# Will this change to a Trainium2 kernel pass its check?

The kernel runs 3 model parts in a row (internvit, dcn, santa) on the 8 cores of one Trainium2 chip. It is written with Tile and Bass and kept as a source tree under src/, which a build step joins into one file. The check builds it, runs it in the instruction-level simulator with the race detector on, and compares the outputs with a reference. The source before the change passes.

## The change

~~~diff
--- a/src/internvit/feed.py
+++ b/src/internvit/feed.py
@@ -4,16 +4,15 @@
 class Up:
     def __init__(self, k, f, m, half):
         self.k, self.f, self.m, self.done, self.out = k, f, m, {}, {}
-        self.h = getattr(m, "h" + half)
+        self.h = [m.hA[:].unsqueeze(1), m.hA1[:].unsqueeze(1)] if half == "A" else [m.hB[:]]
         self.banks = [k.arena.pp[g // 2][:, g % 2, :].rearrange("p (m q) -> p m q", m=4) for g in range(4)]
-    def part(self, g, side=None):
-        k, f = self.k, self.f
+    def part(self, g, i=0):
+        k, f, h, n = self.k, self.f, self.h[i], 128 // len(self.h)
         w = [k.stream.view(f"up{g // 2 * 2 + i}") for i in range(2)]
-        bank, h = self.banks[g].rearrange("p m (s q) -> p m s q", s=2), self.h
-        sides = slice(0, 2) if side is None else slice(side, side + 1)
-        for i in range(4):
-            c = (g % 2 * 4 + i) * P
-            ins = accumulate(k, bank[:, i, sides, :], ((w[j // 4][:, j % 4, c : c + P], h[:, sides, j, :]) for j in range(cfg.KB)))
+        for b in range(4):
+            c = (g % 2 * 4 + b) * P
+            out = self.banks[g][:, b, n * i : n * i + n]
+            ins = accumulate(k, out, ((w[j // 4][:, j % 4, c : c + P], h[:, :, j, :]) for j in range(cfg.KB)))
         self.done[g] = f.pe.tick(ins)
     def gelu(self, g):
         f, nc = self.f, self.k.nc
--- a/src/internvit/mlp.py
+++ b/src/internvit/mlp.py
@@ -16,28 +16,29 @@
         for g in range(4):
             up.part(g, 1)
             up.gelu(g)
-            if g == 1:
+            if g == 2:
                 o = b.project(pp[3][:, 0, :].rearrange("p (k q) -> p k q", k=8))
                 f.finish(o, v.gotB, k.stream.slot("wo0"), k.stream.slot("wo1"))
                 b.residual()
                 f.sp.wait(o, b.x2m)
                 beside(f)
-            if g == 2:
-                b.mean()
-                b.center()
         nc.scalar.preload_act_table_set(LOG_EXP)
+        down(k, f, m, pp[2], up.out, range(2))
+        b.mean()
+        b.center()
+        down(k, f, m, pp[2], up.out, range(2, 5))
         b.variance()
         b.finish()
         b.carry()
         fold(f)
         nc.scalar.preload_act_table_set(GELU)
-        f.finish(up.done[3], m.hA, *(k.stream.slot(f"up{j}") for j in range(4)))
+        f.finish(up.done[3], m.hA, m.hA1, *(k.stream.slot(f"up{j}") for j in range(4)))
         f.finish(b.rsm, pp[3], k.c.eps6)
         f.finish(b.sqm, m.xhB)
         f.finish(b.varied, m.xhB, m.sqB, m.rsB, k.c.ones)
         f.finish(b.carried, m.rsB, m.cB, m.x2B, v.xb, m.db)
         f.finish(up.out[3], pp[0], pp[1])
-        done = down(k, f, m, pp[2], up.out)
+        done = down(k, f, m, pp[2], None, range(5, 16))
         share_a(k, f, m, pp[2], done, b.carried)
         f.finish(done, m.hid, *(k.stream.slot(f"down{j}") for j in range(4)))
 def second_up(k, m):
--- a/src/internvit/norm2.py
+++ b/src/internvit/norm2.py
@@ -9,6 +9,7 @@
         self.got = getattr(v, "got" + name)
         for n in ("x2", "c", "xh", "sq", "rs", "h", "s"):
             setattr(self, "t" + n if n in "hs" else n, getattr(m, n + name))
+        self.own = self.th[:] if name == "A" else self.th[:, 0]
     def wide(self, name):
         return wide(self.k.late.block(cfg.N + name, cfg.KB), cfg.OWN)
     def project(self, bank, blocks=range(cfg.KB)):
@@ -45,7 +46,7 @@
         f.dve.wait(self.rsm, self.cg)
         t = f.dve.tick(nc.vector.tensor_mul(self.c[:], self.c[:], self.rs[:].unsqueeze(1).broadcast_to([P, cfg.KB, cfg.OWN])))
         f.dve.wait(t)
-        self.h = f.dve.tick(nc.vector.tensor_add(self.th[:, 0], self.c[:], self.wide("b_m")))
+        self.h = f.dve.tick(nc.vector.tensor_add(self.own, self.c[:], self.wide("b_m")))
         f.finish(self.h, self.th)
     def carry(self):
         f, nc = self.f, self.k.nc
--- a/src/internvit/plan.py
+++ b/src/internvit/plan.py
@@ -39,7 +39,8 @@
     "beat": ([1], F32, 76128),
 }
 MLP = {
-    "hA": ([2, 8, 64], BF16, 79872),
+    "hA": ([8, 64], BF16, 79872),
+    "hA1": ([8, 64], BF16, 80896),
     "xhA": ([8, 64], BF16, 49152),
     "xhB": ([8, 64], BF16, 82944),
     "sqA": ([8, 64], BF16, 50176),
--- a/src/schedule.py
+++ b/src/schedule.py
@@ -29,7 +29,7 @@
     enter.to_owners(line, v.mixa, v.gotA)
     line.settle()
     half_b.run(k, v, m, att)
-    line.to_sibling(m.hA[:, 1], m.hA[:, 0])
+    line.to_sibling(m.hA1[:], m.hA[:])
     enter.to_owners(line, v.mixb, v.gotB)
     line.settle()
     vmlp.first(k, v, m, lambda f: weights.fold(k, f), lambda f: small_loads(k, f, d, s))
--- a/src/setup.py
+++ b/src/setup.py
@@ -30,5 +30,5 @@
     return v, m, d, s
 def arrivals(v, m, d, s):
     parts = [getattr(p, n) for n in ("yT", "x1all", "d2got", "stall", "h2all") for p in d.parts]
-    return [v.srall, v.gotA, v.gotB, *(getattr(m, n + h) for n in "hg" for h in "AB"), *parts, s.st3all, s.yall, *s.every0.values(), *s.every1.values(), s.got0, s.got1, *s.every2a, *s.every2b]
+    return [v.srall, v.gotA, v.gotB, m.hA1, m.hB, m.gA, m.gB, *parts, s.st3all, s.yall, *s.every0.values(), *s.every1.values(), s.got0, s.got1, *s.every2a, *s.every2b]
 
~~~

## Review

The diff reorders the down projection inside the first MLP, splits hA into two tiles and narrows the waits. This read from the mlp.py hunk is to find out how the callers of down and up.part stand before the change, and whether down accepts a range of blocks.

~~~text
$ cat -n src/internvit/mlp.py | sed -n '1,80p'
1	from src.dcn.parts import COLUMNS as PARTS
2	from src.internvit import config as cfg
3	from src.internvit.feed import Up, down
4	from src.internvit.norm2 import Half
5	from src.common.types import ACT, ALU, GELU, LOG_EXP, wide
6	def first(k, v, m, fold, beside):
7	    nc, pp = k.nc, k.arena.pp
8	    k.pid = nc.vector.partition_id()
9	    with k.flows.section("vit_mlp_a") as f:
10	        k.stream.behind_sends(f, "sd0")
11	        nc.scalar.preload_act_table_set(GELU)
12	        b = Half(k, f, v, m, "B", pp[3][:, 1, 0:128], f.dve)
13	        up = Up(k, f, m, "A")
14	        for g in range(4):
15	            up.part(g, 0)
16	        for g in range(4):
17	            up.part(g, 1)
18	            up.gelu(g)
19	            if g == 1:
20	                o = b.project(pp[3][:, 0, :].rearrange("p (k q) -> p k q", k=8))
21	                f.finish(o, v.gotB, k.stream.slot("wo0"), k.stream.slot("wo1"))
22	                b.residual()
23	                f.sp.wait(o, b.x2m)
24	                beside(f)
25	            if g == 2:
26	                b.mean()
27	                b.center()
28	        nc.scalar.preload_act_table_set(LOG_EXP)
29	        b.variance()
30	        b.finish()
31	        b.carry()
32	        fold(f)
33	        nc.scalar.preload_act_table_set(GELU)
34	        f.finish(up.done[3], m.hA, *(k.stream.slot(f"up{j}") for j in range(4)))
35	        f.finish(b.rsm, pp[3], k.c.eps6)
36	        f.finish(b.sqm, m.xhB)
37	        f.finish(b.varied, m.xhB, m.sqB, m.rsB, k.c.ones)
38	        f.finish(b.carried, m.rsB, m.cB, m.x2B, v.xb, m.db)
39	        f.finish(up.out[3], pp[0], pp[1])
40	        done = down(k, f, m, pp[2], up.out)
41	        share_a(k, f, m, pp[2], done, b.carried)
42	        f.finish(done, m.hid, *(k.stream.slot(f"down{j}") for j in range(4)))
43	def second_up(k, m):
44	    pp = k.arena.pp
45	    with k.flows.section("vit_up_b") as f:
46	        up = Up(k, f, m, "B")
47	        for g in range(4):
48	            up.part(g)
49	            up.gelu(g)
50	        f.finish(down(k, f, m, pp[3], up.out, range(3)), pp[3], k.stream.slot("down0"))
51	        f.finish(up.done[3], m.hB, *(k.stream.slot(f"up{j}") for j in range(4)))
52	        f.finish(up.out[3], m.hid, k.late.cols, pp[0], pp[1])
53	def share_a(k, f, m, pair, done, carried):
54	    nc = k.nc
55	    out = pair[:].rearrange("p b (m q) -> p (b m) q", m=4)
56	    ls = wide(k.late.block(cfg.N + "ls_m", cfg.KB), cfg.OWN)
57	    c, x2, s = m.cA, m.x2A, m.sA
58	    f.dve.wait(done, carried)
59	    sent = f.dve.tick(nc.vector.tensor_mul(s[:], out[:, :, 64:128], ls))
60	    f.finish(sent, s)
61	    t = f.dve.tick(nc.vector.tensor_mul(c[:], out[:, :, 0:64], ls))
62	    f.dve.wait(t)
63	    o = f.dve.tick(nc.vector.tensor_add(c[:], c[:], x2[:]))
64	    f.finish(o, c, x2, pair, k.late.cols)
65	    return sent
66	def share_b(k, f, m, pair, done):
67	    nc, dve, act = k.nc, [], []
68	    f.dve.wait(done)
69	    f.act.wait(done)
70	    for bank in (0, 1):
71	        mine, his = slice(4 * bank, 4 * bank + 4), range(4 - 4 * bank, 8 - 4 * bank)
72	        out = [pair[:, i, :].rearrange("p (m q) -> p m q", m=4) for i in (bank, 1 - bank)]
73	        f.dve.wait(*act)
74	        ls = wide(k.late.block(cfg.N + "ls_m", cfg.KB)[:, mine], cfg.OWN)
75	        dve.append(f.dve.tick(nc.vector.tensor_mul(m.cB[:, mine, :], out[0][:, :, 0:64], ls)))
76	        f.act.wait(*dve[:bank])
77	        for i, j in enumerate(his):
78	            ins = nc.scalar.activation(m.sB[:, j, :], out[1][:, i, 64:128], ACT.Identity, scale=k.late.col(cfg.N + "ls_m", j))
79	        act.append(f.act.tick(ins))
80	    f.finish(dve[1], m.cB, pair, k.late.cols)
~~~

Those lines show first calling down once with up.out after b.carry, and second_up already passing range(3), so down takes a range. This read of src/internvit/feed.py, imported at mlp.py line 3, asks how down uses its start and stop flags, its bank layout and its waits.

~~~text
$ cat -n src/internvit/feed.py | sed -n '1,60p'
1	from src.internvit import config as cfg
2	from src.common.pe import accumulate
3	from src.common.types import ACT, P
4	class Up:
5	    def __init__(self, k, f, m, half):
6	        self.k, self.f, self.m, self.done, self.out = k, f, m, {}, {}
7	        self.h = getattr(m, "h" + half)
8	        self.banks = [k.arena.pp[g // 2][:, g % 2, :].rearrange("p (m q) -> p m q", m=4) for g in range(4)]
9	    def part(self, g, side=None):
10	        k, f = self.k, self.f
11	        w = [k.stream.view(f"up{g // 2 * 2 + i}") for i in range(2)]
12	        bank, h = self.banks[g].rearrange("p m (s q) -> p m s q", s=2), self.h
13	        sides = slice(0, 2) if side is None else slice(side, side + 1)
14	        for i in range(4):
15	            c = (g % 2 * 4 + i) * P
16	            ins = accumulate(k, bank[:, i, sides, :], ((w[j // 4][:, j % 4, c : c + P], h[:, sides, j, :]) for j in range(cfg.KB)))
17	        self.done[g] = f.pe.tick(ins)
18	    def gelu(self, g):
19	        f, nc = self.f, self.k.nc
20	        f.act.wait(self.done[g])
21	        for i in range(4):
22	            ins = nc.scalar.activation(self.m.hid[:, 4 * g + i, :], self.banks[g][:, i, :], ACT.Gelu_apprx_tanh, bias=self.k.late.col(cfg.N + "b_up", 4 * g + i))
23	        self.out[g] = f.act.tick(ins)
24	def down(k, f, m, pair, hid, blocks=range(16)):
25	    nc = k.nc
26	    out = pair[:].rearrange("p b (m q) -> p (b m) q", m=4)
27	    for j in blocks:
28	        w = k.stream.view(f"down{j // 4}")
29	        if hid:
30	            f.pe.wait(hid[j // 4])
31	        for i in range(8):
32	            ins = nc.tensor.matmul(out[:, i, :], w[:, j % 4, i * P : (i + 1) * P], m.hid[:, j, :], start=j == 0 and i % 4 == 0, stop=j == 15, skip_group_check=True)
33	    return f.pe.tick(ins)
~~~

feed.py lines 24-33 show down starts a bank at j 0, stops at j 15, and waits for hid[j // 4] only when hid is given, so the change's call with None for blocks 5 to 15 drops the direct PE wait on up.out[2] and up.out[3] (hazard 1: m.hid). Further hazards: pp[2] in fold, slots of the stream, split hA, shapes in part. Which PE waits does Half in norm2.py, named in the diff, put between the calls of down?

~~~text
$ cat -n src/internvit/norm2.py | sed -n '1,75p'
1	from src.internvit import config as cfg
2	from src.common.norm import center, column_sums, inverse_root
3	from src.common.pe import accumulate
4	from src.common.types import ALU, P, wide
5	class Half:
6	    def __init__(self, k, f, v, m, name, stats, helper):
7	        self.k, self.f, self.v, self.m, self.stats, self.helper = k, f, v, m, stats, helper
8	        self.s = slice(0, 64) if name == "A" else slice(64, 128)
9	        self.got = getattr(v, "got" + name)
10	        for n in ("x2", "c", "xh", "sq", "rs", "h", "s"):
11	            setattr(self, "t" + n if n in "hs" else n, getattr(m, n + name))
12	    def wide(self, name):
13	        return wide(self.k.late.block(cfg.N + name, cfg.KB), cfg.OWN)
14	    def project(self, bank, blocks=range(cfg.KB)):
15	        f, k = self.f, self.k
16	        w = [k.stream.view("wo0"), k.stream.view("wo1")]
17	        for i, m in enumerate(blocks):
18	            ins = accumulate(k, bank[:, i, :], ((w[j // 4][:, j % 4, m * P : (m + 1) * P], self.got[:, j, :]) for j in range(cfg.KB)))
19	        self.projected, self.bank = f.pe.tick(ins), bank
20	        return self.projected
21	    def residual(self, blocks=range(cfg.KB)):
22	        f, nc, v = self.f, self.k.nc, self.v
23	        f.dve.wait(self.projected)
24	        for i, m in enumerate(blocks):
25	            ins = nc.vector.scalar_tensor_tensor(self.x2[:, m, :], self.bank[:, i, :], self.k.late.col(cfg.N + "ls_a", m), v.xb[:, m, self.s], ALU.mult, ALU.add)
26	        self.x2m = f.dve.tick(ins)
27	        self.helper.wait(self.x2m)
28	        copy = nc.scalar.copy if self.helper is f.act else self.helper.eng.tensor_copy
29	        b = slice(blocks[0], blocks[-1] + 1)
30	        self.xhm = self.helper.tick(copy(self.xh[:, b, :], self.x2[:, b, :]))
31	    def mean(self):
32	        self.summed = column_sums(self.k, self.f, self.stats[:, 0:64], self.xh, self.xhm)
33	    def center(self):
34	        f, nc = self.f, self.k.nc
35	        self.cm, self.sqm = center(self.k, f, self.c, self.x2, self.stats[:, 0:64], cfg.D, self.sq, self.helper, self.summed, self.x2m)
36	        f.dve.wait(self.sqm)
37	        self.cg = f.dve.tick(nc.vector.tensor_mul(self.c[:], self.c[:], self.wide("g_m")))
38	    def variance(self, beside=None):
39	        self.varied = column_sums(self.k, self.f, self.stats[:, 64:128], self.sq, self.sqm)
40	        if beside:
41	            beside()
42	        self.rsm = inverse_root(self.k, self.f, self.rs[:], self.stats[:, 64:128], self.k.c.eps6, self.varied, 1.0 / cfg.D)
43	    def finish(self):
44	        f, nc = self.f, self.k.nc
45	        f.dve.wait(self.rsm, self.cg)
46	        t = f.dve.tick(nc.vector.tensor_mul(self.c[:], self.c[:], self.rs[:].unsqueeze(1).broadcast_to([P, cfg.KB, cfg.OWN])))
47	        f.dve.wait(t)
48	        self.h = f.dve.tick(nc.vector.tensor_add(self.th[:, 0], self.c[:], self.wide("b_m")))
49	        f.finish(self.h, self.th)
50	    def carry(self):
51	        f, nc = self.f, self.k.nc
52	        f.dve.wait(self.cm, self.xhm)
53	        self.carried = f.dve.tick(nc.vector.tensor_add(self.x2[:], self.x2[:], wide(self.m.db[:], cfg.OWN)))
~~~

In norm2.py lines 31-42 the PE work of mean and variance is handed xhm and sqm, and line 36 has DVE wait on sqm; nothing there names up.out. Hazard 1 stays open, as fold sits between too. This grep, from fold at mlp.py line 32 and the schedule.py hunk, asks where fold, Flow's wait and finish, the stream slots and the split tiles are defined and used.

~~~text
$ grep -rnE 'def (fold|column_sums|inverse_root|accumulate|center|small_loads|to_sibling|to_owners|section|finish|wait|tick|view|slot|behind_sends|settle|arrivals|live|preload)\b|\bh[AB]\b|arrivals\(|"hid"|m\.hid' src
src/internvit/norm2.py:33:    def center(self):
src/internvit/norm2.py:43:    def finish(self):
src/internvit/feed.py:22:            ins = nc.scalar.activation(self.m.hid[:, 4 * g + i, :], self.banks[g][:, i, :], ACT.Gelu_apprx_tanh, bias=self.k.late.col(cfg.N + "b_up", 4 * g + i))
src/internvit/feed.py:32:            ins = nc.tensor.matmul(out[:, i, :], w[:, j % 4, i * P : (i + 1) * P], m.hid[:, j, :], start=j == 0 and i % 4 == 0, stop=j == 15, skip_group_check=True)
src/internvit/mlp.py:34:        f.finish(up.done[3], m.hA, *(k.stream.slot(f"up{j}") for j in range(4)))
src/internvit/mlp.py:42:        f.finish(done, m.hid, *(k.stream.slot(f"down{j}") for j in range(4)))
src/internvit/mlp.py:51:        f.finish(up.done[3], m.hB, *(k.stream.slot(f"up{j}") for j in range(4)))
src/internvit/mlp.py:52:        f.finish(up.out[3], m.hid, k.late.cols, pp[0], pp[1])
src/internvit/plan.py:42:    "hA": ([2, 8, 64], BF16, 79872),
src/internvit/plan.py:55:    "hid": ([16, 128], BF16, 51200),
src/internvit/plan.py:63:    "hB": ([2, 8, 64], BF16, 67584),
src/internvit/enter.py:4:def to_owners(line, mix, got):
src/schedule.py:16:    pp, tiles = k.arena.pp, arrivals(v, m, d, s)
src/schedule.py:32:    line.to_sibling(m.hA[:, 1], m.hA[:, 0])
src/schedule.py:36:    line.to_sibling(m.hB[:, 1], m.hB[:, 0])
src/schedule.py:68:def small_loads(k, f, d, s):
src/dcn/cross0.py:69:        f.finish(down(k, f, m, pp[3], None, range(3, 6)), m.hid, pp[3], k.stream.slot("down0"), k.stream.slot("down1"))
src/dcn/weights.py:3:def fold(k, f):
src/dcn/cross1.py:68:        f.finish(done, m.hid, pp[3], k.stream.slot("down1"), k.stream.slot("down2"))
src/dcn/cross1.py:80:        f.finish(done, m.hid, k.stream.slot("down3"))
src/common/norm.py:13:def inverse_root(k, f, rs, var, eps, ready, scale=1.0):
src/common/norm.py:19:def column_sums(k, f, out, x, ready):
src/common/norm.py:22:def center(k, f, c, x, sums, width, sq, helper, *ready):
src/common/flow.py:7:    def tick(self, ins):
src/common/flow.py:11:    def wait(self, *marks):
src/common/flow.py:25:    def finish(self, mark, *tensors):
src/common/flow.py:39:    def section(self, name):
src/common/stream.py:11:    def slot(self, key):
src/common/stream.py:13:    def view(self, key, part=0):
src/common/stream.py:28:    def behind_sends(self, flow, upto):
src/common/exchange.py:19:    def settle(self, group=None):
src/common/exchange.py:42:    def to_sibling(self, out, mine):
src/common/pe.py:2:def accumulate(k, out, terms, **flags):
src/setup.py:31:def arrivals(v, m, d, s):
src/santa/plan.py:10:    "hid": ([8, 192], BF16, 77824),
~~~

The grep places fold at src/dcn/weights.py line 3 and wait, finish and section in src/common/flow.py lines 7-39; cross0.py line 69 also passes None for hid, in another section. This read of weights.py, following fold, asks whether fold puts a PE wait on ACT behind up.out[2] and up.out[3], and which PSUM banks it writes while pp[2] would hold partial sums.

~~~text
$ cat -n src/dcn/weights.py | sed -n '1,50p'
1	from src.dcn import config as cfg
2	from src.common.types import ALU, P
3	def fold(k, f):
4	    nc = k.nc
5	    for key in ("c0", "d1"):
6	        w = k.stream.view(key)
7	        k.stream.ready(f.dve, key)
8	        m = f.dve.tick(nc.vector.tensor_add(w[:, 0:8, :], w[:, 0:8, :], w[:, 8:16, :]))
9	        f.finish(m, k.stream.slot(key))
10	def load_columns(k, f, d):
11	    f.finish(k.tail.load(f, f.sp, k.sems.tail), d.pk2)
12	def load_rows(k, f, d, *more):
13	    rows = [(t[:], k.ins[cfg.N + n][:]) for t, n in ((d.gn, "g_n"), (d.bn, "b_n"), (d.bd3, "b_d3"))]
14	    for t, row in (*rows, *more):
15	        mark = f.load(f.sp, k.sems.rows, t, row.partition_broadcast(P))
16	    f.finish(mark, d.gn, d.bn, d.bd3)
17	    return mark
18	def columns(k, f, d, psum):
19	    nc = k.nc
20	    m = k.tail.turn(f, None, psum, f.dve)
21	    f.dve.wait(m)
22	    return f.dve.tick(nc.vector.tensor_scalar(d.bc0[:], k.tail.block(cfg.N + "b_c0", 2), 1.0, None, ALU.add))
~~~

Lines 3-9 of weights.py show fold issuing vector adds and slot finishes, with no PE wait, no PSUM bank and no up.out; so fold does not close hazard 1 and does not touch pp[2]. This read of src/common/flow.py, where the grep put wait and finish, asks whether wait is the sole barrier, whether an engine remembers it, and what finish does in program order.

~~~text
$ cat -n src/common/flow.py | sed -n '1,70p'
1	from contextlib import contextmanager
2	ENGINES = ("pe", "act", "dve", "pool", "sp")
3	SETS = 3
4	class Lane:
5	    def __init__(self, eng, sem, section):
6	        self.eng, self.sem, self.section, self.n, self.seen = eng, sem, section, 0, {}
7	    def tick(self, ins):
8	        ins.then_inc(self.sem, 1)
9	        self.n += 1
10	        return (self.sem, self.n, self.section)
11	    def wait(self, *marks):
12	        for mark in marks:
13	            if mark is not None and mark[2] == self.section and self.seen.get(id(mark[0]), 0) < mark[1]:
14	                self.seen[id(mark[0])] = mark[1]
15	                self.eng.wait_ge(mark[0], mark[1])
16	class Flow:
17	    def __init__(self, done, lanes, section):
18	        self.done, self.lanes, self.section, self.loads = done, lanes, section, {}
19	        for name, lane in lanes.items():
20	            setattr(self, name, lane)
21	    def load(self, lane, sem, out, in_):
22	        lane.eng.dma_start(out=out, in_=in_).then_inc(sem, 16)
23	        self.loads[sem] = self.loads.get(sem, 0) + 16
24	        return (sem, self.loads[sem], self.section)
25	    def finish(self, mark, *tensors):
26	        self.done.setdefault(mark[:2], []).extend(t[:] for t in tensors)
27	    def end(self, *tensors, lanes=ENGINES):
28	        for name in lanes:
29	            if self.lanes[name].n:
30	                self.finish((self.lanes[name].sem, self.lanes[name].n), *tensors)
31	class Flows:
32	    def __init__(self, tc):
33	        nc = tc.nc
34	        self.tc, self.count = tc, 0
35	        self.engines = dict(pe=nc.tensor, act=nc.scalar, dve=nc.vector, pool=nc.gpsimd, sp=nc.sync)
36	        shared = dict(pool=tc.alloc_semaphore("pool"), sp=None)
37	        self.sems = [shared | {e: tc.alloc_semaphore(f"{e}{i}") for e in ENGINES[:3]} for i in range(SETS)]
38	    @contextmanager
39	    def section(self, name):
40	        sems = self.sems[self.count % SETS]
41	        self.count += 1
42	        done = {}
43	        flow = Flow(done, {e: Lane(self.engines[e], sems[e], self.count) for e in ENGINES}, self.count)
44	        with self.tc.tile_critical(name=name, done=done):
45	            yield flow
46	            for lane in flow.lanes.values():
47	                if lane.n:
48	                    done.setdefault((lane.sem, lane.n), [])
49	            for sem, n in flow.loads.items():
50	                done.setdefault((sem, n), [])
~~~

flow.py lines 11-15 make a PE wait exist where a mark of the same section with a higher count is passed to it, and finish at lines 25-26 records a mark without a wait; so mlp.py line 39 does not guard m.hid. This read of src/common/norm.py, found by the grep at lines 13-22, asks whether column_sums, center or inverse_root make PE wait on ACT, or on a DVE or other step behind gelu of groups 2 and 3.

~~~text
$ cat -n src/common/norm.py | sed -n '1,50p'
1	from src.common.pe import accumulate
2	from src.common.types import ACT, ALU, P
3	def statistics(k, f, st, x, n, *ready):
4	    f.dve.wait(*ready)
5	    width = x.shape[1] // n
6	    for i in range(n):
7	        ins = k.nc.vector.bn_stats(st[:, i, :], x[:, i * width : (i + 1) * width])
8	    return f.dve.tick(ins)
9	def aggregate(k, f, mv, parts):
10	    for out, part in zip(mv, parts, strict=True):
11	        ins = k.nc.vector.bn_aggr(out, part)
12	    return f.dve.tick(ins)
13	def inverse_root(k, f, rs, var, eps, ready, scale=1.0):
14	    nc = k.nc
15	    f.act.wait(ready)
16	    m = f.act.tick(nc.scalar.activation(rs, var, ACT.Ln, bias=eps[:], scale=scale))
17	    f.act.wait(m)
18	    return f.act.tick(nc.scalar.activation(rs, rs, ACT.Exp, scale=-0.5))
19	def column_sums(k, f, out, x, ready):
20	    f.pe.wait(ready)
21	    return f.pe.tick(accumulate(k, out, ((k.c.ones[:], x[:, j, :]) for j in range(x.shape[1]))))
22	def center(k, f, c, x, sums, width, sq, helper, *ready):
23	    nc, n = k.nc, x.shape[1]
24	    f.dve.wait(*ready)
25	    bc = sums.unsqueeze(1).broadcast_to([P, n, sums.shape[1]])
26	    cm = f.dve.tick(nc.vector.scalar_tensor_tensor(c[:], bc, -1.0 / width, x[:], ALU.mult, ALU.add))
27	    helper.wait(cm)
28	    if helper is f.act:
29	        return cm, f.act.tick(nc.scalar.activation(sq[:], c[:], ACT.Square))
30	    return cm, helper.tick(helper.eng.tensor_tensor(sq[:], c[:], c[:], ALU.mult))
~~~

norm.py lines 13-30 show column_sums waiting on PE only for the mark it is given, and center with the DVE helper of mlp.py line 12 ticking DVE; no ACT mark reaches PE there, so hazard 1 is still unguarded so far. This read of src/common/stream.py, placed by the grep at lines 11-28, asks whether view adds a PE wait and whether an early view of down0 or down1 can block (hazard 2, deadlock).

~~~text
$ cat -n src/common/stream.py | sed -n '1,60p'
1	class Stream:
2	    def __init__(self, tc, arena):
3	        self.arena = arena
4	        self.sems = [tc.alloc_semaphore(f"slot_{i}") for i in range(len(arena.ring))]
5	        self.keys, self.loads, self.slots, self.marks = [], {}, {}, {}
6	        self.next = 0
7	    def plan(self, loads, slots):
8	        for (key, parts), slot in zip(loads, slots, strict=True):
9	            self.keys.append(key)
10	            self.loads[key], self.slots[key] = parts, slot
11	    def slot(self, key):
12	        return self.arena.ring[self.slots[key]]
13	    def view(self, key, part=0):
14	        at = 0
15	        for i, (_, (a, b)) in enumerate(self.loads[key]):
16	            if i == part:
17	                return self.slot(key)[:, at : at + a * b].rearrange("p (a b) -> p a b", a=a)
18	            at += a * b
19	    def issue(self, flow, upto, credit=None):
20	        flow.sp.wait(credit)
21	        last = self.keys.index(upto)
22	        while self.next <= last:
23	            key = self.keys[self.next]
24	            for part, (src, _) in enumerate(self.loads[key]):
25	                self.marks[key] = flow.load(flow.sp, self.sems[self.slots[key]], self.view(key, part), src)
26	            flow.finish(self.marks[key], self.slot(key))
27	            self.next += 1
28	    def behind_sends(self, flow, upto):
29	        m = flow.pool.tick(flow.pool.eng.memset(self.beat[:], 0.0))
30	        flow.finish(m, self.beat)
31	        self.issue(flow, upto, m)
32	    def ready(self, lane, key):
33	        lane.wait(self.marks[key])
~~~

stream.py lines 13-18 show view adding no wait, and at lines 32-33 ready waits on the lane that its caller gives, so an earlier down0 or down1 view adds no wait of its own; hazard 2 looks unlikely in this section, and view guards nothing of hid. This read of schedule.py from the diff's hunk asks what small_loads (line 68) makes PE or ACT wait on, and whether to_sibling of hA at line 32 is settled before vmlp.first (hazard 3).

~~~text
$ cat -n src/schedule.py | sed -n '12,78p'
12	from src.setup import arrivals, setup
13	SEMS = 30
14	def run(k):
15	    v, m, d, s = setup(k)
16	    pp, tiles = k.arena.pp, arrivals(v, m, d, s)
17	    att = Attend(k, v, (pp[0], pp[3]), [pp[2][:, i, :] for i in range(2)], [pp[1][:, i, :] for i in range(2)])
18	    ln1.padding(k, v)
19	    consts.make(k)
20	    with k.x.line(SEMS, [t[:] for t in tiles]) as line:
21	        internvit(k, line, v, m, d, s, att)
22	        dcn(k, line, m, d, s)
23	        tokens(k, line, m, d, s)
24	def internvit(k, line, v, m, d, s, att):
25	    ln1.statistics(k, v, lambda f, *ready: qkv.prepare(k, f, v, *ready))
26	    line.gather((v.srall[0 : ln1.ROWS], v.sr[0 : ln1.ROWS], "R p c -> S p R c"))
27	    ln1.own_rows(k, v)
28	    enter.run(k, v, att)
29	    enter.to_owners(line, v.mixa, v.gotA)
30	    line.settle()
31	    half_b.run(k, v, m, att)
32	    line.to_sibling(m.hA[:, 1], m.hA[:, 0])
33	    enter.to_owners(line, v.mixb, v.gotB)
34	    line.settle()
35	    vmlp.first(k, v, m, lambda f: weights.fold(k, f), lambda f: small_loads(k, f, d, s))
36	    line.to_sibling(m.hB[:, 1], m.hB[:, 0])
37	    line.settle()
38	    line.to_sibling(m.gA[:], m.sA[:])
39	    vmlp.second_up(k, m)
40	    vmlp.total_a(k, m)
41	    first, *rest = [(p.yT, getattr(m, "y0A" + p.name), "R p j q -> S p R j q") for p in d.parts]
42	    line.gather(first)
43	    line.gather(*rest)
44	def dcn(k, line, m, d, s):
45	    a, b, c = d.parts
46	    x1 = lambda p: line.gather((p.x1all, p.x1h, "R p m c -> S p R m c"))
47	    d2 = lambda p: (p.d2got, p.d2p, "R p s c -> s p R c")
48	    st = lambda p: (p.stall[0 : p.rows], p.st[0 : p.rows], "R p b c -> S p R b c")
49	    h2 = lambda p: (p.h2all, p.h2, "R p c -> S p R c")
50	    cross0.run(k, d, m)
51	    x1(a), line.swap(d2(a)), x1(c)
52	    cross1.run_a(k, d, m)
53	    line.gather(h2(a)), line.gather(st(a)), x1(b)
54	    finish.run_a(k, d, s)
55	    line.gather((s.st3all[0 : a.rows], d.st3[0 : a.rows], "R p b c -> S p R b c"))
56	    line.gather((s.yall, d.y1T, "R p m t -> S p R m t"))
57	    tokens_sent = line.keep_count()
58	    line.swap(d2(b), d2(c))
59	    others = cross1.others(k, d, m, s)
60	    line.to_sibling(m.gB[:], m.sB[:])
61	    line.settle(tokens_sent)
62	    with k.flows.section("santa_load") as f:
63	        k.stream.behind_sends(f, "sd3")
64	    vmlp.total_b(k, m)
65	    line.to_first(own_rows(s, m, "A"))
66	    smlp.run_up(k, s, *others)
67	    line.gather(*(tile(p) for tile in (st, h2) for p in (b, c)))
68	def small_loads(k, f, d, s):
69	    b_down = k.ins[santa.N + "b_down"]
70	    weights.load_columns(k, f, d)
71	    own = [(s.bd[:, P * i : P * i + P], b_down[bass.ds(k.spid * P + 1024 * i, P)]) for i in range(2)]
72	    f.finish(weights.load_rows(k, f, d, *own), s.bd)
73	def rows(s, p):
74	    every = s.every1[p.name]
75	    return lambda r: every[0 : p.rows, r], p.y1[0 : p.rows], every
76	def own_rows(s, m, half):
77	    every = s.every0[half]
78	    return lambda r: every[:, r], getattr(m, "y0r" + half)[:], every
~~~

schedule.py lines 68-72 show small_loads issuing loads and a finish, with load_rows on sp, so it gives PE no gelu mark; line 34 settles before vmlp.first at line 35. Hazard 4 is the diff's part, where a flat out meets h of two free axes. This grep of the library asks which checks matmul makes on the shapes of its output and moving operand.

~~~text
$ grep -rnE 'def matmul\(|(assert|if) .*(moving|rhs|ifmap).*(shape|size|free|ndim)|matmul.*(shape|size) (mismatch|must)' lib/concourse
(library or docs, not printed)
~~~

The grep pointed to lib/concourse/bass_primitives_rust.pyi line 720 for matmul and to no shape check of it; the other lines are in kernels/einsum.py and a numerics/pe.py helper. This read around line 720 of the stub asks whether its text demands equal axes or an equal count of elements, which decides hazard 4 for the flat out of second_up.

~~~text
$ cat -n lib/concourse/bass_primitives_rust.pyi | sed -n '715,774p'
(library or docs, not printed)
~~~

The stub at lines 720-731 gives signatures alone, so it does not settle hazard 4, the axes of out and h; it stays open. For hazard 3, this read of src/common/exchange.py, where the grep put settle and to_sibling at lines 19 and 42, asks whether the send keeps its source hA and the arriving hA1 ordered once hA is no longer in the arrivals of schedule.py line 16.

~~~text
$ cat -n src/common/exchange.py | sed -n '1,75p'
1	from collections import Counter
2	from contextlib import contextmanager
3	from concourse import mybir
4	from concourse.replica_groups import get_cc_xor_peer_info, get_hbm_peer
5	from src.common.types import CORES, GROUPS
6	class Group:
7	    def __init__(self, sem):
8	        self.sem, self.broadcasts, self.single, self.sources = sem, 0, Counter(), []
9	class Line:
10	    def __init__(self, tc, cc):
11	        self.tc, self.cc, self.used = tc, cc, 0
12	        self.keep_count()
13	    def _sem(self):
14	        self.used += 1
15	        return self.cc.sems[self.used - 1]
16	    def keep_count(self):
17	        before, self.sent = getattr(self, "sent", None), Group(self._sem())
18	        return before
19	    def settle(self, group=None):
20	        g = group or self.sent
21	        if g.single:
22	            for arm in self.tc.SwitchCoreId([mybir.EngineType.Pool], n=128):
23	                self.cc.wait_inc(g.sem, g.broadcasts + g.single[arm.logical], acquire_for_writing=g.sources, block_collective=True)
24	        else:
25	            self.cc.wait_inc(g.sem, g.broadcasts, acquire_for_writing=g.sources, block_collective=True)
26	        g.broadcasts, g.single, g.sources = 0, Counter(), []
27	    def _broadcast(self, items, kind):
28	        sem, g, total = self._sem(), self.sent, 0
29	        for out, mine, pattern in items:
30	            g.broadcasts += self.tc.nc.gpsimd.remote_dma_broadcast_local_sem_inc
31	            g.sources.append(mine[:])
32	            total += self.cc.remote_dma_broadcast_einops(out[:], mine[:], remote_sem=sem, local_sem=g.sem, **{kind: pattern})
33	        self.cc.wait_inc(sem, total, acquire=[out[:] for out, _, _ in items])
34	    def _single(self, arm, to, out, mine, sem):
35	        g = self.sent
36	        g.single[arm] += bin(to["dma_engine_mask"]).count("1")
37	        self.cc.remote_dma(out, mine, remote_sem=sem, local_sem=g.sem, **to)
38	    def gather(self, *items):
39	        self._broadcast(items, "repeat")
40	    def swap(self, *items):
41	        self._broadcast(items, "rearrange")
42	    def to_sibling(self, out, mine):
43	        sem = self._sem()
44	        self.sent.sources.append(mine)
45	        for arm in self.tc.SwitchCoreId([mybir.EngineType.Pool], n=128):
46	            peer = get_hbm_peer(arm.pa)
47	            to = dict(pid=peer.peer_pid, routing_id=peer.peer_routing_id, dma_engine_mask=peer.peer_dma_mask)
48	            self._single(arm.logical, to, out, mine, sem)
49	        self.cc.wait_inc(sem, 16, acquire=[out])
50	    def to_first(self, *items):
51	        sem = self._sem()
52	        self.sent.sources += [mine for _, mine, _ in items]
53	        route = lambda core, rank, node: get_cc_xor_peer_info(core, rank, node_id_4=node)
54	        total = sum(bin(route(r, r, 0).peer_dma_mask).count("1") for r in range(1, CORES))
55	        for arm in self.tc.SwitchCoreId([mybir.EngineType.Pool], n=128):
56	            rank = arm.logical % CORES
57	            if rank:
58	                peer = route(arm.logical, rank, arm.node_id_4)
59	                to = dict(pid=peer.peer_pid, routing_id=peer.peer_routing_id, dma_engine_mask=peer.peer_dma_mask)
60	                for slot, mine, _ in items:
61	                    self._single(arm.logical, to, slot(rank), mine, sem)
62	            else:
63	                self.cc.wait_inc(sem, total * len(items), acquire=[every[:] for _, _, every in items])
64	class Exchange:
65	    def __init__(self, k):
66	        self.k = k
67	    @contextmanager
68	    def line(self, n, outs):
69	        with self.k.tc.collective(replica_groups=GROUPS, sems=n, shared_outs=outs) as cc:
70	            yield Line(self.k.tc, cc)
~~~

exchange.py lines 42-49 list hA as a source, acquired for writing at settle (line 23, since _single fills g.single), and pass hA1 as acquire to a wait_inc with count 16; the diff puts hA1 in arrivals and adds it to finish, so hazard 3 shows no fault. Earlier tenants of those bytes were not read and hazard 4, the axes, stays open. Does the simulator confirm that hazard 1, m.hid, decides the run?

## Verdict

1. The change splits hA, moves parts of down earlier, and passes None as hid for blocks 5 to 15.
2. Before, down received up.out for range(16); feed.py lines 29-30 made PE wait for each gelu group, j // 4, before line 32 read m.hid.
3. Now blocks 0-1 and 2-4 wait for up.out[0] and up.out[1]. Blocks 8-15 read what gelu groups 2 and 3 write on ACT (feed.py lines 20-23), and no down call of first waits for their marks: the two early calls get up.out but stop at block 4, and the last gets None.
4. Substitutes: column_sums waits on PE for xhm and sqm (norm.py line 20, norm2.py lines 32 and 39). Both are DVE marks, because mlp.py line 12 gives f.dve as helper; center waits on DVE for summed and x2m. fold (weights.py lines 3-9) has vector adds. view (stream.py lines 13-18) has no wait, and finish (flow.py lines 25-26) records a mark without waiting. PE is therefore unordered with gelu 2 and 3: this should fire.
5. Early down blocks add no wait for a slot through view; the old section also used them without ready, so a deadlock is unlikely.
6. hA remains a source at settle and hA1 is acquired (exchange.py lines 42-49). Earlier tenants of those bytes were not read: open, low weight.
7. The flat out against two free axes in second_up was not settled by the stub: open, a possible refusal, lower weight than step 4.

Forecast: data race.

## The check

~~~text
tile_stack_internvit_dcn_santa.py: 37 modules, 1717 lines
E   concourse.bass_interp.WorkerRaceCondition: Worker process crashed during simulation: 1 (exit code 1), 2 (exit code 1), 3 (exit code 1), 4 (exit code 1), 5 (exit code 1), 6 (exit code 1), 7 (exit code 1), 8 (exit code 1)
E   Worker 1 raised bass_rust.RaceCondition: Single-core race (core 0)
E   READ(timed_kernel/mlp_hid_169) without proper synchronization with prior op WRITE(timed_kernel/mlp_hid_169) which is Activation instruction #92, but this READ is only synchronized with Activation instructions through #91.
E   Prior Instruction I-1831 : ACT Activation wait:S[dve0]>=14 out=[dt.bfloat16@timed_kernel/mlp_hid_169_set+1024:[[2048, 128], [1, 128]]] in=[dt.float32@pp1_set:[[1024, 128], [1, 128]], dt.float32@timed_kernel/vit_cols1_148_set+40:[[64, 128], [1, 1]], 1, 0] func=ActivationFunctionType.Gelu_apprx_tanh  layer=timed_kernel
E   Current Instruction I-2065 :  PE Matmult wait:S[slot_8]>=16 out=[dt.float32@pp2_set:[[1024, 128], [1, 128]]] in=[dt.bfloat16@timed_kernel/mlp_hid_169_set+1024:[[2048, 128], [1, 128]], dt.bfloat16@timed_kernel/ring8_102_set:[[4096, 128], [1, 128]]] start_tensor_calc=False stop_tensor_calc=False tile_size=(128, 128) tile_position=(0, 0)  layer=timed_kernel
E   Prior WRITE AP: PhysicalAccessPattern(ap=[[2048, 128], [1, 128]], offset=1024, dtype=dt.bfloat16, dynamic_ap_info=None, memref='timed_kernel/mlp_hid_169', memsetref='timed_kernel/mlp_hid_169_set', shape_register=None, bass_ap=None)
E   Current READ AP: PhysicalAccessPattern(ap=[[2048, 128], [1, 128]], offset=1024, dtype=dt.bfloat16, dynamic_ap_info=None, memref='timed_kernel/mlp_hid_169', memsetref='timed_kernel/mlp_hid_169_set', shape_register=None, bass_ap=None)
E   Shadow view of prior WRITE:443
E   Shadow view of current READ:443
E   Prior Instruction Traceback:
E     File "test_sim_stack_internvit_dcn_santa.py", line 1161, in test_tile_stack_internvit_dcn_santa
E       _rtest()
E     File "test_sim_stack_internvit_dcn_santa.py", line 867, in test_tile_stack_internvit_dcn_santa
E       _ret = tile_stack_internvit_dcn_santa_kernel(tc, ins, outs)
E     File "src/main.py:23, in tile_stack_internvit_dcn_santa_kernel
E       schedule__run(k)
E     File "src/schedule.py:21, in schedule__run
E       schedule__internvit(k, line, v, m, d, s, att)
E     File "src/schedule.py:35, in schedule__internvit
E       internvit_mlp__first(k, v, m, lambda f: dcn_weights__fold(k, f), lambda f: schedule__small_loads(k, f, d, s))
E     File "src/internvit/mlp.py:18, in internvit_mlp__first
E       up.gelu(g)
E     File "src/internvit/feed.py:21, in gelu
E       ins = nc.scalar.activation(self.m.hid[:, 4 * g + i, :], self.banks[g][:, i, :], common_types__ACT.Gelu_apprx_tanh, bias=self.k.late.col(internvit_config__N + "b_up", 4 * g + i))
E   Current Instruction Traceback:
E     File "test_sim_stack_internvit_dcn_santa.py", line 1161, in test_tile_stack_internvit_dcn_santa
E       _rtest()
E     File "test_sim_stack_internvit_dcn_santa.py", line 867, in test_tile_stack_internvit_dcn_santa
E       _ret = tile_stack_internvit_dcn_santa_kernel(tc, ins, outs)
E     File "src/main.py:23, in tile_stack_internvit_dcn_santa_kernel
E       schedule__run(k)
E     File "src/schedule.py:21, in schedule__run
E       schedule__internvit(k, line, v, m, d, s, att)
E     File "src/schedule.py:35, in schedule__internvit
E       internvit_mlp__first(k, v, m, lambda f: dcn_weights__fold(k, f), lambda f: schedule__small_loads(k, f, d, s))
E     File "src/internvit/mlp.py:41, in internvit_mlp__first
E       done = internvit_feed__down(k, f, m, pp[2], None, range(5, 16))
E     File "src/internvit/feed.py:31, in internvit_feed__down
E       ins = nc.tensor.matmul(out[:, i, :], w[:, j % 4, i * common_types__P : (i + 1) * common_types__P], m.hid[:, j, :], start=j == 0 and i % 4 == 0, stop=j == 15, skip_group_check=True)
E   caused by RuntimeError: in instruction I-2065: OpDebugInfo(OpDebugInfoData { op_name: None, tensorizer_id: None, filename: Some("tile_stack_internvit_dcn_santa.py"), lineno: Some(738), bass_funcname: Some("internvit_feed__down"), kernel_name: Some("test_tile_stack_internvit_dcn_santa:timed_kernel"), 
E   (The other workers' errors are in this exception's `raised`, and on stderr.)
1 failed
~~~

## Finding the cause

The output answers yes: the race detector names the PE read of mlp_hid at feed.py line 31 of the changed source (line 32 in the listing above), reached from mlp.py line 41, against the ACT gelu of feed.py line 21 (line 22 in the listing, whose numbers are used for feed.py below), reached from mlp.py line 18. With mlp.py line 41 giving down the marks again, does the check still report anything, including on the open axes of part?

The detector reports an unsynchronised PE read of mlp_hid at offset 1024 in a row of 2048 elements, so block 8 of 16 blocks of 128. The prior write is the first gelu activation of group 2 (feed.py line 22 stores block 4 * g + i). PE is synchronised with ACT through instruction 91, and that write is number 92: the earlier down calls waited for up.out[0] and up.out[1], the marks of groups 0 and 1. The change's last call, mlp.py line 41, passes None for range(5, 16), so the condition at feed.py line 29 skips the waits on up.out[2] and up.out[3] at line 30. No other step that was read on PE supplies them: column_sums waits for DVE marks, and fold issues no PE wait.

~~~diff
--- a/src/internvit/mlp.py
+++ b/src/internvit/mlp.py
@@ -38,7 +38,7 @@
         f.finish(b.varied, m.xhB, m.sqB, m.rsB, k.c.ones)
         f.finish(b.carried, m.rsB, m.cB, m.x2B, v.xb, m.db)
         f.finish(up.out[3], pp[0], pp[1])
-        done = down(k, f, m, pp[2], None, range(5, 16))
+        done = down(k, f, m, pp[2], up.out, range(5, 16))
         share_a(k, f, m, pp[2], done, b.carried)
         f.finish(done, m.hid, *(k.stream.slot(f"down{j}") for j in range(4)))
 def second_up(k, m):
~~~

The race on mlp_hid should go away, because PE waits for up.out[2] before block 8 and up.out[3] before block 12. ACT reaches both gelu groups without needing these blocks, so no deadlock is expected. The check likely passes; the axes in second_up are the remaining doubt.

~~~text
tile_stack_internvit_dcn_santa.py: 37 modules, 1717 lines
Relative error of output 0 in the simulator: 2.665e-03
Relative error of output 1 in the simulator: 4.486e-03
Relative error of output 2 in the simulator: 5.110e-03
1 passed
~~~

## Why

The changed src/internvit/mlp.py split the down projection of first into three calls and passed None as hid to the last, range(5, 16). In src/internvit/feed.py, down waits on PE for hid[j // 4] only when hid is given, so the waits on up.out[2] and up.out[3] disappeared there. The earlier calls had waited only for gelu groups 0 and 1. The race detector reported the PE read of block 8 of m.hid against the ACT write numbered 92, with PE synchronised only through 91. Restoring up.out in that one call, with the rest of the change kept, made the check pass.

In the section vit_mlp_a, the source before the change and the repaired version gave every down call up.out and passed, while the version that withheld it for blocks 5 to 15 raced on m.hid.

Read before the verdict: src/internvit/mlp.py:1-80, src/internvit/feed.py:1-60, src/internvit/norm2.py:1-75, src/dcn/weights.py:1-50, src/common/flow.py:1-70, src/common/norm.py:1-50, src/common/stream.py:1-60, src/schedule.py:12-78, lib/concourse/bass_primitives_rust.pyi:715-774, src/common/exchange.py:1-75.
